# Will this change to a Trainium2 kernel pass its check?

The kernel runs 3 model parts in a row (pe, gru, lumina) on the 8 cores of one Trainium2 chip. It is written with Tile and Bass and kept as a source tree under src/, which a build step joins into one file. The check builds it, runs it in the instruction-level simulator with the race detector on, and compares the outputs with a reference. The source before the change passes.

## The change

~~~diff
--- a/src/lumina/mod.py
+++ b/src/lumina/mod.py
@@ -5,11 +5,10 @@
 def vector(k, which, c=0, count=1):
     at = KC * which + c
     return k.sb.l_mod[:, :, :].rearrange("p r j -> p (r j)")[:, at : at + count]
-def condition(k, batch, bank, free):
+def condition(k, batch, bank):
     nc, sb = k.nc, k.sb
     ps = sb.bank_bf(bank)[:, 0:KC]
     batch.done(k.pe)
-    k.pe.after(*free)
     k.act.after(k.pe, k.pe.mark(nc.tensor.transpose(ps, sb.v_cond[:, :], sb.k_ident[0:KC, 0:KC])))
     nc.scalar.copy(sb.l_c1[:, :], ps)
     k.pool.after(k.act, k.act.mark(nc.scalar.activation(out=sb.l_th[:, :], in_=ps, func=ACT.Tanh, scale=0.5)))
--- a/src/pe/attention.py
+++ b/src/pe/attention.py
@@ -5,8 +5,8 @@
 BANKS_NARROW, BANKS_WIDE, BANKS_FIRST = banks.of("max")[:1], banks.of("max")[1:2], banks.of("max_first")[::2]
 BANKS_SCORE, BANKS_OUT, BANKS_EARLY = banks.of("score"), banks.of("out"), banks.of("tile")[:2]
 JOBS = [(j, h) for j in range(len(CHUNKS)) for h in range(2)]
-WAIT, SPARE = 2, 11
-EARLY = 2
+WAIT, SPARE = -3, 11
+EARLY = 1
 LATER = (1, 3)
 class State:
     def __init__(self, k, p):
--- a/src/pe/first.py
+++ b/src/pe/first.py
@@ -52,7 +52,7 @@
         for part in project.product(self.k, self.p, n, which, line):
             part()
     def values(self, n, line):
-        project.turn_values(self.k, self.p, n, (self.k.pool, self.k.silu))
+        project.turn_values(self.k, self.p, n, (self.k.act, self.tables[2]))
         project.values(self.k, self.p, n, line)
     def spread(self, *which):
         sb, c = self.k.sb, CHUNKS[LOCAL]
@@ -77,7 +77,8 @@
         k.cols = vectors.turn(k, self.loads.late, project.BANK_SPARE)
     def condition(self):
         k = self.k
-        k.silu = mod.condition(k, self.loads.cond, project.BANK_SPARE, (k.act, max(self.tables.values())))
+        k.silu = mod.condition(k, self.loads.cond, project.BANK_SPARE)
+        self.angles.copied = k.act.n
         tables.use(k, tables.ATTENTION)
 def run(k, loads):
     f = First(k, loads)
@@ -97,64 +98,66 @@
     f.send(1, k.act)
     f.sums(2, 0, 1)
     f.root(2)
-    f.bias()
+    f.condition()
     f.scale(1)
     f.turn(1)
     f.keep(1)
     f.scale(2)
     f.turn(2)
     f.keep(2)
+    f.bias()
     f.gain()
     f.blank(2)
     f.spread()
     warm(k, project.BANK_SPARE, 3)
+    f.table()
+    f.spread(0)
     f.ready(0)
     f.product(0, K)
-    f.table()
-    f.spread(0)
     f.product(0, Q)
     f.angled(0, K)
+    f.table(0)
     f.product(0, V, k.dve)
     f.angled(0, Q)
-    f.table(0)
     f.spread(1)
+    f.blank(3, 4, 5, 6, 7)
     f.summed(0, K, k.act)
     f.summed(0, Q, k.dve)
     f.table(1)
-    f.condition()
-    f.blank(3, 4, 5, 6, 7)
     f.ready(1)
     f.product(1, K)
     f.product(1, Q)
     f.angled(1, K)
     f.summed(1, K, k.act)
     f.angled(1, Q)
+    f.product(1, V, k.dve)
     f.summed(1, Q, k.dve)
     f.blank(8, 9)
     consts.load_minus(k, loads.minus)
     vectors.load_late(k, loads.late)
-    s = attention.begin(k, f.p, f.n)
-    for part in project.product(k, f.p, 1, V, parts=4):
-        s.early(k, 1)
-        part()
     f.ready(2)
     f.product(2, K)
-    s.early(k, 1)
+    p = f.p
+    calls = lambda which, bank, free: project.product(k, p, 2, which, None, 4, bank, free)
+    part = calls(Q, project.BANKS_PRODUCT[V], lambda: p.raw[1, V])
+    s = attention.begin(k, p, f.n)
+    for i in range(2):
+        s.early(k, 1)
+        part[i]()
     f.angled(2, K)
+    part[2]()
+    part[3]()
     f.summed(2, K, k.act)
     loads.minus.done(k.pe)
-    s.early(k, 3)
+    s.early(k, 2)
     f.values(0, k.act)
     f.values(1, k.act)
-    p = f.p
     def queries():
         f.angled(2, Q)
         k.pe.after(*p.values[2])
         f.summed(2, Q, k.dve, project.BANK_SPARE)
-    calls = lambda which, bank, free: project.product(k, p, 2, which, None, 4, bank, free)
-    none = lambda: None
-    p.beside = (*calls(Q, project.BANKS_PRODUCT[V], lambda: p.raw[1, V]), none)
-    p.late = (*calls(V, project.BANK_SPARE, lambda: p.values[1]), lambda: f.values(2, k.act), queries)
+    p.beside = (*calls(V, project.BANK_SPARE, lambda: p.values[1]), lambda: None)
+    p.late = (lambda: f.values(2, k.act), lambda: None, queries)
     p.vectors = f.vectors
     return p, s
 
--- a/src/pe/layer.py
+++ b/src/pe/layer.py
@@ -17,12 +17,9 @@
     loads = Loads(k)
     k.x.open(k.pool, k.sb.x_open)
     consts.load(k, loads.consts)
-    load.x_and_weights(k, loads.x, loads.qkv)
     vectors.load_early(k, loads.early)
     tables.use(k, tables.GATES)
-    loads.qkv.done(k.sp)
-    load.angles(k, loads.angles)
-    load.condition(k, loads.cond)
+    load.x_and_weights(k, loads)
     return loads
 def run(k):
     nc, sb = k.nc, k.sb
--- a/src/pe/load.py
+++ b/src/pe/load.py
@@ -5,15 +5,15 @@
     x = k.ins["pe_x"][:, :]
     by_slot, by_block = x.rearrange("(i c b) d -> c b i d", c=CORES, b=16), x.rearrange("(i c b) d -> c i b d", c=CORES, b=16)
     return [by_slot[c, :, 0:8] for c in range(CORES)], [by_block[c, 8:10] for c in range(CORES)]
-def x_and_weights(k, tiles, weights):
-    block = lambda t: tiles[t].load(k.nc.sync, k.sb.pe_x[:, t - 1], k.ins["pe_x"][(7 + t) * P : (8 + t) * P, :])
-    weight = lambda i, name: weights.load(k.nc.sync, k.sb.w_qkv[:, i], k.ins[name][:, :].rearrange("(p k) n -> p k n", k=8))
-    tiles[0].load_own(k.nc.sync, k.sb.pe_xo[:, 0], own_rows(k)[0])
-    block(1)
-    block(2)
-    weight(1, "pe_w_k")
-    weight(0, "pe_w_q")
-    weight(2, "pe_w_v")
+def x_and_weights(k, loads):
+    loads.x[0].load_own(k.nc.sync, k.sb.pe_xo[:, 0], own_rows(k)[0])
+    loads.x[0].done(k.sp)
+    for t in (1, 2):
+        loads.x[t].load(k.nc.sync, k.sb.pe_x[:, t - 1], k.ins["pe_x"][(7 + t) * P : (8 + t) * P, :])
+    angles(k, loads.angles)
+    loads.cond.load(k.nc.sync, k.sb.v_cond[:, :], vectors.rows_of(k.ins["lumina_cond"]))
+    for i, name in ((1, "pe_w_k"), (0, "pe_w_q"), (2, "pe_w_v")):
+        loads.qkv.load(k.nc.sync, k.sb.w_qkv[:, i], k.ins[name][:, :].rearrange("(p k) n -> p k n", k=8))
 def last_rows(k, batch):
     batch.load_own(k.nc.sync, k.sb.pe_xo[0:32, 1], own_rows(k)[1])
 def angles(k, batch):
@@ -21,8 +21,6 @@
         src = k.ins[name][:, :]
         batch.load(k.nc.sync, k.sb.pe_angn2[:, i], src[1024:1280].rearrange("(t p) d -> p t d", p=P))
         batch.load(k.nc.sync, k.sb.pe_angn[:, i].rearrange("p t d -> p (t d)"), src[0:1024].rearrange("(p t) d -> p (t d)", t=8))
-def condition(k, batch):
-    batch.load(k.nc.sync, k.sb.v_cond[:, :], vectors.rows_of(k.ins["lumina_cond"]))
 def output_weights(k):
     src = k.ins["pe_w_o"][:, :].rearrange("(k p) n -> p k n", p=128)
     return [(f"w_o{i}", k.sb.w_o[:, 4 * i : 4 * i + 4], src[:, 4 * i : 4 * i + 4]) for i in range(2)]
~~~

## Review

The diff reorders src/pe/first.py, drops the wait free from mod.condition, and changes WAIT and EARLY. This look asks what First's methods wait on.

~~~text
$ cat -n src/pe/first.py | sed -n '1,80p'
1	from src.common import banks, consts, rope, tables, vectors
2	from src.common.warm import warm
3	from src.lumina import mod
4	from src.pe import attention, norm, project
5	from src.pe.config import CHUNKS, GATHERED, LOCAL, ORDER, by_block
6	from src.pe.project import K, Q, V
7	IDLE = (4, 1, 1)
8	BANKS_TILE = banks.of("tile")
9	def blank(k, i):
10	    sb, j, h = k.sb, i // 2 % 2, i % 2
11	    cols = slice(640 * j, 640 * j + 640)
12	    part, value = ((sb.pe_qa[64:128, h, cols], 0.0), (sb.pe_ka[64:128, h, cols], 1.0), (sb.pe_va[:, 5 * h : 5 * h + 5, 64:192], 1.0))[i // 4]
13	    k.pool.after(k.pool, k.pool.n)
14	    return k.pool.chain(k.nc.gpsimd.memset(part, value))
15	def gathered(table, cols):
16	    src, out = cols.rearrange("p (t i c h) -> p i c h t", t=8, i=8, c=8), []
17	    for i in GATHERED:
18	        first, blocks, at, n, _, _ = CHUNKS[i]
19	        dst = table[:, at : at + n].rearrange("p (c i h t) -> p i c h t", c=8, i=blocks, t=8)
20	        out.append((dst, src[:, first : first + blocks]))
21	    return out
22	class First:
23	    def __init__(self, k, loads):
24	        self.k, self.loads, self.n, self.p = k, loads, norm.Norm(), project.Chunks()
25	        self.angles, self.fold, self.make, self.tables = rope.Tables(k.sb.pe_angx, project.BANK_SPARE), project.Fold(), {}, {}
26	    def sums(self, t, *halves):
27	        norm.sums(self.k, self.n, t, self.loads.x[t], halves)
28	    def root(self, t):
29	        norm.root(self.k, self.n, t)
30	    def blank(self, *parts):
31	        for i in parts:
32	            self.p.blank = blank(self.k, i)
33	    def scale(self, t):
34	        norm.scale(self.k, self.n, t)
35	    def turn(self, t):
36	        norm.turn(self.k, self.n, t, BANKS_TILE[t], project.BANK_SPARE, IDLE[t])
37	    def send(self, i, line):
38	        norm.send(self.k, self.n, i, BANKS_TILE[norm.OWN], line)
39	    def keep(self, t):
40	        norm.keep(self.k, self.n, t, BANKS_TILE[t])
41	    def early(self):
42	        self.vector = vectors.turn_early(self.k, self.loads.early, project.BANKS_PRODUCT[V])
43	    def bias(self):
44	        project.fold_bias(self.k, self.fold, self.loads.qkv, self.vector)
45	    def gain(self):
46	        project.fold_gain(self.k, self.fold, self.vector)
47	    def ready(self, n):
48	        for pair in self.fold.scaled:
49	            self.k.pe.after(*pair)
50	        norm.ready(self.k, self.n, self.k.pe, ORDER[n])
51	    def product(self, n, which, line=None):
52	        for part in project.product(self.k, self.p, n, which, line):
53	            part()
54	    def values(self, n, line):
55	        project.turn_values(self.k, self.p, n, (self.k.pool, self.k.silu))
56	        project.values(self.k, self.p, n, line)
57	    def spread(self, *which):
58	        sb, c = self.k.sb, CHUNKS[LOCAL]
59	        tables = (sb.pe_cosT, sb.pe_sinT)
60	        self.loads.angles.done(self.k.pool)
61	        if which:
62	            jobs = [(sb.pe_angn[:, a], lambda cols, a=a: gathered(tables[a], cols)) for a in which]
63	        else:
64	            jobs = [(sb.pe_angn2[:, a], lambda cols, a=a: [(by_block(tables[a], c), cols.rearrange("p (i c b) -> p i c b", c=8, b=16))]) for a in range(2)]
65	        self.make[which] = self.angles.spread(self.k, jobs)
66	    def table(self, *which):
67	        mark = self.make[which]()
68	        for n in (1, 2) if which else (0,):
69	            self.tables[n] = mark
70	    def angled(self, n, which):
71	        project.angled(self.k, self.p, n, self.tables[n], which)
72	    def summed(self, n, which, line, bank=None):
73	        project.summed(self.k, self.p, n, which, line, bank)
74	    def vectors(self):
75	        k = self.k
76	        self.p.turns[2, Q].hold(k.pe)
77	        k.cols = vectors.turn(k, self.loads.late, project.BANK_SPARE)
78	    def condition(self):
79	        k = self.k
80	        k.silu = mod.condition(k, self.loads.cond, project.BANK_SPARE, (k.act, max(self.tables.values())))
~~~

Lines 25, 36, 77 and 80 put rope tables, norm.turn, late vectors and condition on project.BANK_SPARE; line 80 handed the table marks to condition as free. Hazard one: condition now runs between root(2) and turn(1), so bank sharing may be unordered. From line 36: what does norm.turn do with BANK_SPARE and IDLE, and what does it wait for?

~~~text
$ cat -n src/pe/norm.py | sed -n '1,75p'
1	from src.common import consts
2	from src.common.names import ALU, CORES, P
3	from src.common.warm import warm
4	from src.pe.config import CHUNKS, EPS, GATHERED, KC, LOCAL
5	OWN, LAST = 0, (1, 2)
6	class Norm:
7	    def __init__(self):
8	        self.sums, self.stats, self.roots, self.rows, self.turned, self.copied = {}, {}, {}, {}, {}, {}
9	def rows_of(k, t):
10	    return k.sb.pe_x[:, t - 1] if t else k.sb.pe_xo[:, 0]
11	def sums(k, s, t, x_batch, halves):
12	    x_batch.done(k.dve)
13	    for half in halves:
14	        s.sums[t] = k.dve.mark(k.nc.vector.bn_stats(k.sb.v_st[:, t, half], rows_of(k, t)[:, 512 * half : 512 * half + 512]))
15	def root(k, s, t):
16	    nc, sb, rs = k.nc, k.sb, k.sb.v_rs[:, t : t + 1]
17	    k.dve.after(k.dve, s.sums[t])
18	    s.stats[t] = k.dve.mark(nc.vector.bn_aggr(sb.v_mv[:, t], sb.v_st[:, t].rearrange("p a b -> p (a b)")))
19	    k.pool.after(k.dve, s.stats[t])
20	    k.pool.chain(nc.gpsimd.tensor_scalar_add(rs, sb.v_mv[:, t, 1:2], EPS))
21	    s.roots[t] = k.pool.mark(consts.inverse_root(k, rs, 1))
22	def scale(k, s, t):
23	    nc, sb = k.nc, k.sb
24	    k.dve.after(k.pool, s.roots[t])
25	    k.dve.after(k.dve, s.stats[t])
26	    s.rows[t] = k.dve.mark(
27	        nc.vector.tensor_scalar(out=sb.pe_hn[:, t], in0=rows_of(k, t), scalar1=sb.v_mv[:, t, 0:1], scalar2=sb.v_rs[:, t : t + 1], op0=ALU.subtract, op1=ALU.mult)
28	    )
29	def turned_rows(k, bank):
30	    return k.sb.bank_bf(bank).rearrange("p (k t) -> p k t", k=KC)
31	def turn(k, s, t, bank, spare, idle):
32	    ps = turned_rows(k, bank)
33	    warm(k, spare, idle)
34	    k.pe.after(k.dve, s.rows[t])
35	    for c in range(KC):
36	        inst = k.nc.tensor.transpose(ps[:, c], k.sb.pe_hn[:, t, c:1024:KC], k.sb.k_ident[:, :])
37	    s.turned[t] = k.pe.mark(inst)
38	def send(k, s, i, bank, line):
39	    nc, sb = k.nc, k.sb
40	    line.after(k.pe, s.turned[OWN])
41	    if i:
42	        line.after(*s.copied[OWN, i - 1])
43	    copy = nc.scalar.copy if line is k.act else nc.vector.tensor_copy
44	    first, blocks = CHUNKS[i][:2]
45	    src = turned_rows(k, bank).rearrange("p k (b i) -> p k i b", i=8)[:, :, first : first + blocks]
46	    s.copied[OWN, i] = line, line.mark(copy(sb.pe_hs[:, i].rearrange("p k (i b) -> p k i b", b=16), src))
47	    k.pool.after(*s.copied[OWN, i])
48	    k.x.gather(f"h{i}", inputs(k, i).rearrange("p r k t -> p r (k t)"), sb.pe_hs[:, i].rearrange("p k t -> p (k t)"))
49	def keep(k, s, t, bank):
50	    _, blocks, _, _, _, _ = CHUNKS[LOCAL]
51	    dst = k.sb.pe_hT2[:, :, :].rearrange("p k (c i b) -> p k i c b", c=CORES, i=blocks)[:, :, t - LAST[0]]
52	    k.act.after(k.pe, s.turned[t])
53	    s.copied[t] = k.act, k.act.mark(k.nc.scalar.copy(dst, turned_rows(k, bank).rearrange("p k (c b) -> p k c b", b=16)))
54	def inputs(k, i):
55	    return (k.sb.pe_hT0, k.sb.pe_hT1)[i][:, :, :, :]
56	def columns(k, i, c):
57	    return inputs(k, i)[:, :, c] if i in GATHERED else k.sb.pe_hT2[:, c]
58	def ready(k, s, line, i):
59	    if i in GATHERED:
60	        k.x.arrived(line, f"h{i}")
61	    for t in () if i in GATHERED else LAST:
62	        line.after(*s.copied[t])
~~~

The lines of src/pe/first.py named warm with project.BANK_SPARE and imported it from src.common.warm at line 2. The change puts condition ahead of turn(1), turn(2) and the later warm of three. This look asks what warm writes in the bank, and whether it waits for any reader of that bank.

~~~text
$ cat -n src/common/warm.py | sed -n '1,30p'
1	def warm(k, bank, count):
2	    rhs = k.sb.k_mats[:, :, :].rearrange("p a b -> p (a b)")
3	    for _ in range(count):
4	        k.nc.tensor.matmul(k.sb.bank(bank), lhsT=k.sb.k_ident[:, :], rhs=rhs, start=True, stop=True)
~~~

src/common/warm.py lines 3-4 show matmuls into the whole bank with no wait, and norm.turn line 33 issues them before the wait at line 34. Hazard one is concrete: turn(1) may overwrite the condition transpose while ACT reads. Hazards two and three: angles.copied and reordered chunk 2 queues. What did run issue before, and in which order?

~~~text
$ cat -n src/pe/first.py | sed -n '78,157p'
78	    def condition(self):
79	        k = self.k
80	        k.silu = mod.condition(k, self.loads.cond, project.BANK_SPARE, (k.act, max(self.tables.values())))
81	        tables.use(k, tables.ATTENTION)
82	def run(k, loads):
83	    f = First(k, loads)
84	    loads.consts.done(k.pe)
85	    k.blank = k.pool.chain(k.nc.gpsimd.memset(k.sb.pe_xo[:, 1], 0.0))
86	    f.blank(0, 1)
87	    f.sums(0, 0, 1)
88	    f.root(0)
89	    warm(k, project.BANK_SPARE, 3)
90	    f.early()
91	    f.sums(1, 0)
92	    f.scale(0)
93	    f.turn(0)
94	    f.send(0, k.act)
95	    f.sums(1, 1)
96	    f.root(1)
97	    f.send(1, k.act)
98	    f.sums(2, 0, 1)
99	    f.root(2)
100	    f.bias()
101	    f.scale(1)
102	    f.turn(1)
103	    f.keep(1)
104	    f.scale(2)
105	    f.turn(2)
106	    f.keep(2)
107	    f.gain()
108	    f.blank(2)
109	    f.spread()
110	    warm(k, project.BANK_SPARE, 3)
111	    f.ready(0)
112	    f.product(0, K)
113	    f.table()
114	    f.spread(0)
115	    f.product(0, Q)
116	    f.angled(0, K)
117	    f.product(0, V, k.dve)
118	    f.angled(0, Q)
119	    f.table(0)
120	    f.spread(1)
121	    f.summed(0, K, k.act)
122	    f.summed(0, Q, k.dve)
123	    f.table(1)
124	    f.condition()
125	    f.blank(3, 4, 5, 6, 7)
126	    f.ready(1)
127	    f.product(1, K)
128	    f.product(1, Q)
129	    f.angled(1, K)
130	    f.summed(1, K, k.act)
131	    f.angled(1, Q)
132	    f.summed(1, Q, k.dve)
133	    f.blank(8, 9)
134	    consts.load_minus(k, loads.minus)
135	    vectors.load_late(k, loads.late)
136	    s = attention.begin(k, f.p, f.n)
137	    for part in project.product(k, f.p, 1, V, parts=4):
138	        s.early(k, 1)
139	        part()
140	    f.ready(2)
141	    f.product(2, K)
142	    s.early(k, 1)
143	    f.angled(2, K)
144	    f.summed(2, K, k.act)
145	    loads.minus.done(k.pe)
146	    s.early(k, 3)
147	    f.values(0, k.act)
148	    f.values(1, k.act)
149	    p = f.p
150	    def queries():
151	        f.angled(2, Q)
152	        k.pe.after(*p.values[2])
153	        f.summed(2, Q, k.dve, project.BANK_SPARE)
154	    calls = lambda which, bank, free: project.product(k, p, 2, which, None, 4, bank, free)
155	    none = lambda: None
156	    p.beside = (*calls(Q, project.BANKS_PRODUCT[V], lambda: p.raw[1, V]), none)
157	    p.late = (*calls(V, project.BANK_SPARE, lambda: p.values[1]), lambda: f.values(2, k.act), queries)
~~~

Lines 99-105 run root(2), bias, scale(1), turn(1); the change puts condition in place of bias, so warm(1) follows the condition transpose on PE. From the call mod.condition at line 80: who reads the transposed bank, and does the function make PE wait for those reads before returning?

~~~text
$ cat -n src/lumina/mod.py | sed -n '1,60p'
1	from src.common import banks, vectors
2	from src.common.names import ACT, P
3	from src.lumina.config import GAIN_A, GAIN_M, KC, SHIFT_A
4	BANK = banks.of("mod")
5	def vector(k, which, c=0, count=1):
6	    at = KC * which + c
7	    return k.sb.l_mod[:, :, :].rearrange("p r j -> p (r j)")[:, at : at + count]
8	def condition(k, batch, bank, free):
9	    nc, sb = k.nc, k.sb
10	    ps = sb.bank_bf(bank)[:, 0:KC]
11	    batch.done(k.pe)
12	    k.pe.after(*free)
13	    k.act.after(k.pe, k.pe.mark(nc.tensor.transpose(ps, sb.v_cond[:, :], sb.k_ident[0:KC, 0:KC])))
14	    nc.scalar.copy(sb.l_c1[:, :], ps)
15	    k.pool.after(k.act, k.act.mark(nc.scalar.activation(out=sb.l_th[:, :], in_=ps, func=ACT.Tanh, scale=0.5)))
16	    k.pool.chain(nc.gpsimd.tensor_mul(sb.l_c0[:, :], sb.l_th[:, :], sb.l_c1[:, :]))
17	    k.pool.chain(nc.gpsimd.tensor_add(sb.l_c0[:, :], sb.l_c0[:, :], sb.l_c1[:, :]))
18	    return k.pool.chain(nc.gpsimd.tensor_scalar_mul(sb.l_silu[:, :], sb.l_c0[:, :], 0.5))
19	def chunk(k, j, silu):
20	    nc, sb = k.nc, k.sb
21	    k.pe.after(k.pool, silu)
22	    for i in range(3):
23	        k.stream.wait(k.pe, f"l_mod{i}")
24	    for c in range(KC):
25	        inst = nc.tensor.matmul(sb.bank(BANK)[:, j : j + 1], lhsT=sb.l_w_mod[:, c, j * P : (j + 1) * P], rhs=sb.l_silu[:, c : c + 1], start=(c == 0), stop=(c == KC - 1))
26	    return inst
27	def columns(k, silu, blocks):
28	    for j in blocks:
29	        inst = chunk(k, j, silu)
30	    return k.pe.mark(inst)
31	def keep(k, mark):
32	    k.dve.after(k.pe, mark)
33	    return k.dve.mark(k.nc.vector.tensor_add(k.sb.l_modown[:, :], k.sb.bank(BANK)[:, 0:9], vectors.col(k, "lumina_b_mod", 0, 9)))
34	def send(k, read, past):
35	    for line, m in (*past, (k.dve, read)):
36	        k.pool.after(line, m)
37	    k.x.gather("mod", k.sb.l_mod[:, :, :], k.sb.l_modown[:, :])
38	def gains(k):
39	    nc, sb = k.nc, k.sb
40	    k.x.arrived(k.dve, "mod")
41	    nc.vector.tensor_copy(sb.l_sh[:, :], vector(k, SHIFT_A, 0, KC))
42	    nc.vector.tensor_scalar_add(sb.l_g1[:, :], vector(k, GAIN_A, 0, KC), 1.0)
43	    return k.dve.mark(nc.vector.tensor_scalar_add(sb.l_g2[:, :], vector(k, GAIN_M, 0, KC), 1.0))
~~~

mod.condition lines 13-15 put a PE transpose, then ACT copy and Tanh of the bank; no line there makes PE wait for ACT afterwards. From project.BANK_SPARE and sb.bank_bf: do warm's whole-bank view and the KC columns share a bank, and what does k_mats amount to?

~~~text
$ grep -rnE 'BANK_SPARE|def bank|k_mats|def (after|mark|chain|done|load_own|hold)\b|"(tile|product|spare|max|max_first|score)"|KC =' src
src/pe/first.py:8:BANKS_TILE = banks.of("tile")
src/pe/first.py:25:        self.angles, self.fold, self.make, self.tables = rope.Tables(k.sb.pe_angx, project.BANK_SPARE), project.Fold(), {}, {}
src/pe/first.py:36:        norm.turn(self.k, self.n, t, BANKS_TILE[t], project.BANK_SPARE, IDLE[t])
src/pe/first.py:77:        k.cols = vectors.turn(k, self.loads.late, project.BANK_SPARE)
src/pe/first.py:80:        k.silu = mod.condition(k, self.loads.cond, project.BANK_SPARE, (k.act, max(self.tables.values())))
src/pe/first.py:89:    warm(k, project.BANK_SPARE, 3)
src/pe/first.py:110:    warm(k, project.BANK_SPARE, 3)
src/pe/first.py:153:        f.summed(2, Q, k.dve, project.BANK_SPARE)
src/pe/first.py:157:    p.late = (*calls(V, project.BANK_SPARE, lambda: p.values[1]), lambda: f.values(2, k.act), queries)
src/pe/config.py:3:KC = WIDTH // P
src/pe/project.py:6:BANKS_PRODUCT, BANKS_TURN, BANK_SPARE = [banks.of(n) for n in ("q", "k", "v")], banks.of("pair"), banks.of("spare")
src/pe/project.py:79:    ps = k.sb.bank_bf(BANK_SPARE)[:, 0:cols]
src/pe/project.py:90:    src = k.sb.bank_bf(BANK_SPARE)[:, 0:cols].rearrange("p (t h e) -> p t h e", h=2, e=64)
src/pe/attention.py:5:BANKS_NARROW, BANKS_WIDE, BANKS_FIRST = banks.of("max")[:1], banks.of("max")[1:2], banks.of("max_first")[::2]
src/pe/attention.py:6:BANKS_SCORE, BANKS_OUT, BANKS_EARLY = banks.of("score"), banks.of("out"), banks.of("tile")[:2]
src/gru/config.py:3:KC = 6
src/common/warm.py:2:    rhs = k.sb.k_mats[:, :, :].rearrange("p a b -> p (a b)")
src/common/arena.py:31:    def bank(self, first, count=1):
src/common/arena.py:33:    def bank_bf(self, first, count=1):
src/common/banks.py:3:    ("tile", (0, 1, 4), "start", "qkv", ()),
src/common/banks.py:6:    ("pair", (4, 5), "start", "qkv", ("tile",)),
src/common/banks.py:8:    ("spare", (7,), "start", "qkv", ()),
src/common/banks.py:9:    ("max", (0, 1, 2), "att", "att", ()),
src/common/banks.py:10:    ("max_first", (1, 2, 3, 4), "att", "att", ("max",)),
src/common/banks.py:11:    ("score", (3, 4, 5), "att", "att", ("max_first",)),
src/common/banks.py:13:    ("own", (1, 2), "att", "att", ("max", "max_first")),
src/common/banks.py:14:    ("mod", (0,), "att", "att", ("max",)),
src/common/lines.py:8:    def mark(self, inst):
src/common/lines.py:12:    def chain(self, inst):
src/common/lines.py:16:    def after(self, line, value):
src/common/lines.py:27:    def load_own(self, engine, out, by_rank):
src/common/lines.py:31:    def done(self, line):
src/common/consts.py:5:    ("k_mats", 0, (P, 4, P), BF, "start", "end"),
src/common/consts.py:21:    sb.k_ident, sb.k_turn, sb.k_head, sb.k_ones = (sb.k_mats[:, i] for i in range(4))
src/common/consts.py:25:    batch.load(nc.scalar, sb.k_mats[:, :, :].rearrange("p a b -> p (a b)"), packed[:, :])
src/common/rope.py:35:    def hold(self, line):
src/lumina/output.py:6:BANKS, BANKS_SUM, BANKS_NORM, BANK_SPARE = (banks.of(n) for n in ("part", "sum", "l_norm", "warm_wo2"))
src/lumina/output.py:46:        warm(k, BANK_SPARE, count)
src/lumina/plan.py:71:HEADS_USE = ("k_mats", "k_minus", "pe_y0", "g_hT", "g_w_o", "g_b_o", "g_yT", "l_qa", "l_ka", "l_va", "l_m2", "l_PT", "l_lnr", "l_rl", "l_mix", "l_w_o", "l_send", "l_recv")
src/lumina/plan.py:72:MIDDLE_USE = ("k_mats", "k_eps", "g_yT", "g_y1", "l_mod", "l_g2", "l_recv", "l_x2", "l_xT", "l_x2b", "l_c", "l_sq2", "l_rstd", "l_h2", "l_h2all")
(41 lines in all)
~~~

Spare is bank 7 at banks.py line 8, and k_mats is 4 by P columns, so warm and the transpose share that bank; likely at the same bytes. BANK_SPARE sits with rope.Tables, whose class is likely in src/common/rope.py. Which waits guard its bank, and what does angles.copied set?

~~~text
$ cat -n src/common/rope.py | sed -n '1,60p'
1	from src.common.names import P
2	class Tables:
3	    def __init__(self, wide, bank):
4	        self.wide, self.bank, self.turned, self.copied = wide, bank, 0, 0
5	    def spread(self, k, jobs):
6	        nc, at = k.nc, 0
7	        k.pool.after(k.pe, self.turned)
8	        for angles, _ in jobs:
9	            n = angles.shape[1]
10	            src = angles.unsqueeze(3).broadcast_to([P, n, 32, 2])
11	            for half in range(2):
12	                spread = k.pool.mark(nc.gpsimd.tensor_copy(self.wide[:, at : at + n, half], src))
13	            at += n
14	        return lambda: self.turn(k, jobs, spread)
15	    def turn(self, k, jobs, spread):
16	        nc, sb, at = k.nc, k.sb, 0
17	        k.pe.after(k.pool, spread)
18	        k.pe.after(k.act, self.copied)
19	        ps, todo = sb.bank_bf(self.bank), []
20	        for angles, copies in jobs:
21	            n = angles.shape[1]
22	            for t in range(at, at + n):
23	                src = self.wide[:, t].rearrange("p h i two -> p (h i two)")
24	                inst = nc.tensor.transpose(ps[:, t * P : (t + 1) * P], src, sb.k_ident[:, :])
25	            todo += copies(ps[:, at * P : (at + n) * P])
26	            at += n
27	        self.turned = k.pe.mark(inst)
28	        k.act.after(k.pe, self.turned)
29	        for dst, src in todo:
30	            self.copied = k.act.mark(nc.scalar.copy(dst, src))
31	        return self.copied
32	class Turn:
33	    def __init__(self, raw, turned, read):
34	        self.raw, self.turned, self.read = raw, turned, read
35	    def hold(self, line):
36	        for pair in self.read:
37	            line.after(*pair)
38	def products(k, raw, raw_mark, cos, sin, t1, t2, free):
39	    k.dve.after(*raw_mark)
40	    k.dve.after(k.pe, free)
41	    k.nc.vector.tensor_mul(t1, raw, cos)
42	    return k.dve.mark(k.nc.vector.tensor_mul(t2, raw, sin))
43	def add(k, mark, bank, n, t1, t2, outs):
44	    nc, sb = k.nc, k.sb
45	    ps = sb.bank(bank)[:, 0:n]
46	    k.pe.after(k.dve, mark)
47	    nc.tensor.matmul(ps, lhsT=sb.k_ident[:, :], rhs=t1, start=True, stop=False)
48	    turned = k.pe.mark(nc.tensor.matmul(ps, lhsT=sb.k_turn[:, :], rhs=t2, start=False, stop=True))
49	    read = []
50	    for rows, dst, line in outs:
51	        line.after(k.pe, turned)
52	        read.append((line, line.mark((nc.scalar.copy if line is k.act else nc.vector.tensor_copy)(dst, ps[rows]))))
53	    return Turn(mark, turned, read)
~~~

The grep pointed to src/common/lines.py for mark at line 8, chain at line 12 and after at line 16. Hazard one turns on whether PE gains any hidden wait on ACT. This look asks whether these methods put a wait on the engine only where called.

~~~text
$ cat -n src/common/lines.py | sed -n '1,50p'
1	from src.common.cores import arms
2	class Line:
3	    def __init__(self, tc, engine, name):
4	        self.e, self.name = engine, name
5	        self.sem = tc.alloc_semaphore(f"line_{name}")
6	        self.n = 0
7	        self.seen = {}
8	    def mark(self, inst):
9	        inst.then_inc(self.sem, 1)
10	        self.n += 1
11	        return self.n
12	    def chain(self, inst):
13	        value = self.mark(inst)
14	        self.after(self, value)
15	        return value
16	    def after(self, line, value):
17	        if value and self.seen.get(line.name, 0) < value:
18	            self.e.wait_ge(line.sem, value)
19	            self.seen[line.name] = value
20	class Batch:
21	    def __init__(self, tc, name):
22	        self.name, self.sem, self.n = name, tc.alloc_semaphore(f"batch_{name}"), 0
23	    def load(self, engine, out, in_):
24	        engine.dma_start(out=out, in_=in_).then_inc(self.sem, 16)
25	        self.n += 16
26	        return self
27	    def load_own(self, engine, out, by_rank):
28	        for _, rank in arms(engine):
29	            engine.dma_start(out=out, in_=by_rank[rank]).then_inc(self.sem, 16)
30	        self.n += 16
31	    def done(self, line):
32	        if line.seen.get(self.name, 0) < self.n:
33	            line.e.wait_ge(self.sem, self.n)
34	            line.seen[self.name] = self.n
~~~

rope.Tables waits on copied at line 18 before its transposes, so the assignment guards them; lines.py 16-19 add a wait only when called, so warm gets none. From arena.py lines 31-33 of the grep: are bank and bank_bf views of one raw memory?

~~~text
$ cat -n src/common/arena.py | sed -n '1,50p'
1	from src.common.names import BF, F32, P
2	from src.common.stages import STAGES
3	FIRST, END = 16512, 229344
4	BANK = 512
5	WIDTH = {BF: 2, F32: 4}
6	def row_bytes(shape, dtype):
7	    n = WIDTH[dtype]
8	    for d in shape[1:]:
9	        n *= d
10	    return n
11	def clash(a, b):
12	    (_, at_a, shape_a, type_a, from_a, to_a), (_, at_b, shape_b, type_b, from_b, to_b) = a, b
13	    bytes_meet = at_a < at_b + row_bytes(shape_b, type_b) and at_b < at_a + row_bytes(shape_a, type_a)
14	    stage = STAGES.index
15	    return bytes_meet and stage(from_a) <= stage(to_b) and stage(from_b) <= stage(to_a)
16	class Arena:
17	    def __init__(self, nc, rows):
18	        self.rows = list(rows)
19	        for i, a in enumerate(self.rows):
20	            assert a[1] % 32 == 0 and FIRST + a[1] + row_bytes(a[2], a[3]) <= END, a
21	            for b in self.rows[:i]:
22	                assert not clash(a, b), (a, b)
23	        self._whole = {}
24	        for name, at, shape, dtype, _, _ in self.rows:
25	            self._whole[name] = nc.alloc_sbuf_tensor_at(name, list(shape), dtype, offset=FIRST + at)
26	            setattr(self, name, self._whole[name])
27	        self._psum = nc.alloc_psum_tensor("psum_banks", [P, 8 * BANK], F32)
28	    def whole(self, names):
29	        shapes = {name: shape for name, _, shape, _, _, _ in self.rows}
30	        return [*(self._whole[n][tuple(slice(None) for _ in shapes[n])] for n in names), self._psum[:, :]]
31	    def bank(self, first, count=1):
32	        return self._psum[:, first * BANK : (first + count) * BANK]
33	    def bank_bf(self, first, count=1):
34	        return self.bank(first, count).bitcast(BF)
~~~

arena.py lines 27-34 make bank and bank_bf views of the same raw PSUM tensor, so warm covers the KC columns that ACT reads. From the diff's EARLY of 1: how is it used, and what do the reordered early parts pop?

~~~text
$ cat -n src/pe/attention.py | sed -n '1,80p'
1	from src.common import banks, softmax
2	from src.common.names import AXIS, P
3	from src.pe.config import CHUNKS, ORDER, SCALE, TILES
4	PIECES = ((0, 512), (512, 768))
5	BANKS_NARROW, BANKS_WIDE, BANKS_FIRST = banks.of("max")[:1], banks.of("max")[1:2], banks.of("max_first")[::2]
6	BANKS_SCORE, BANKS_OUT, BANKS_EARLY = banks.of("score"), banks.of("out"), banks.of("tile")[:2]
7	JOBS = [(j, h) for j in range(len(CHUNKS)) for h in range(2)]
8	WAIT, SPARE = 2, 11
9	EARLY = 2
10	LATER = (1, 3)
11	class State:
12	    def __init__(self, k, p):
13	        self.p = p
14	        self.narrow, self.wide, self.wide_first = (softmax.Pass(slots) for slots in (BANKS_NARROW, BANKS_WIDE, BANKS_FIRST))
15	        self.score_ring, self.early_ring = softmax.Pass(BANKS_SCORE), softmax.Pass(BANKS_EARLY)
16	        self.rows, self.scored, self.weighed, self.inverse, self.divided = {}, {}, {}, {}, {}
17	        self.first, self.maxes, row = [], [], None
18	        for i, job in enumerate(JOBS):
19	            first, second, finish = max_units(k, self, job, i < EARLY)
20	            self.first += first if i < EARLY else []
21	            units = second if i < EARLY else [unit for pair in zip(first, second) for unit in pair]
22	            at = 0 if i == 1 else 2
23	            self.maxes += [*units[:at], *([row] if row else []), *units[at:]]
24	            row = finish
25	        self.maxes += [lambda: None, row]
26	    def early(self, k, count):
27	        for _ in range(count):
28	            self.first.pop(0)()
29	def max_units(k, s, job, early):
30	    sb, nc = k.sb, k.nc
31	    j, h = job
32	    _, _, t0, n, _, _ = CHUNKS[j]
33	    tiles = n // P
34	    m, marks = sb.pe_m1[:, h, 0:tiles], []
35	    def unit(t, i):
36	        k0, width = PIECES[i]
37	        if (t, i) == (0, 0):
38	            s.p.turns[ORDER.index(j), 0].hold(k.pe)
39	        ring = ((s.early_ring if early else s.narrow), (s.wide if s.score_ring.count else s.wide_first))[i]
40	        softmax.max_unit(k, ring, sb.pe_qa[:, h, t0 + t * P : t0 + (t + 1) * P], sb.pe_ka[:, h], k0, width, sb.pe_m2[:, h, t, i : i + 1])
41	        if (t, i) == (tiles - 1, 1):
42	            k.dve.after(*ring.read[ring.count - 1])
43	            marks.append(k.dve.mark(nc.vector.reduce_max(out=m, in_=sb.pe_m2[:, h, 0:tiles], axis=AXIS.X)))
44	    def finish():
45	        s.rows[job] = k.act, softmax.max_rows(k, m, marks[0], tiles, s.narrow, sb.pe_qa[64:65, h, t0 : t0 + n], k.act)
46	    return [lambda t=t: unit(t, 0) for t in range(tiles)], [lambda t=t: unit(t, 1) for t in range(tiles)], finish
47	def units_of(job):
48	    tiles = 512 // CHUNKS[job[0]][3]
49	    return [(job, t, tiles) for t in range(0, TILES, tiles)]
50	def score(k, s, job, t, tiles):
51	    sb, (j, h) = k.sb, job
52	    _, _, t0, n, _, _ = CHUNKS[j]
53	    probs = (sb.pe_PT0, sb.pe_PT1)[h]
54	    if t == 0:
55	        k.pe.after(*s.rows[job])
56	    free = (k.pe, s.weighed.get((j - 1, h, t + tiles - 1)))
57	    keys = [sb.pe_ka[:, h, u * P : (u + 1) * P] for u in range(t, t + tiles)]
58	    s.scored[job, t] = softmax.score_unit(k, s.score_ring, sb.pe_qa[:, h, t0 : t0 + n], keys, n, SCALE, probs[:, t : t + tiles, 0:n], free)
59	def value(k, s, job, t, tiles):
60	    sb, (j, h) = k.sb, job
61	    n = CHUNKS[j][3]
62	    probs = (sb.pe_PT0, sb.pe_PT1)[h]
63	    if t == 0:
64	        k.pe.after(k.dve, s.divided.get((j - 1, h)))
65	    for u in range(t, t + tiles):
66	        s.weighed[j, h, u] = softmax.value_unit(k, sb.bank(BANKS_OUT[h])[:, 0:n], sb.pe_va[:, u, h * P : h * P + P], probs[:, u, 0:n], s.scored[job, t], u == 0, u == TILES - 1)
67	def invert(k, s, job):
68	    sb, (j, h) = k.sb, job
69	    n = CHUNKS[j][3]
70	    mine, sums = softmax.halves(h == 1)
71	    k.act.after(k.pe, s.weighed[j, h, TILES - 1])
72	    k.act.after(k.dve, s.divided.get((j - 1, h)))
73	    k.act.chain(softmax.log(k, sb.pe_ln[mine, 0:n], sb.bank(BANKS_OUT[h])[sums, 0:n]))
74	    s.inverse[job] = k.act.mark(softmax.inverse(k, sb.pe_rl[mine, 0:n], sb.pe_ln[mine, 0:n]))
75	def divide(k, s, job):
76	    sb, (j, h) = k.sb, job
77	    _, _, _, n, each, own = CHUNKS[j]
78	    mine = softmax.halves(h == 1)[0]
79	    src = sb.bank(BANKS_OUT[h])[mine, 0:n].rearrange("p (c w) -> p c w", w=each)
80	    rec = sb.pe_rl[mine, 0:n].rearrange("p (c w) -> p c w", w=each)
~~~

The arena lines settled the bank overlap. Still open from the diff: bias moved after keep(2), and products with bank and free taken from p.raw and p.values in a new order. This look asks what fold_bias and product wait on.

~~~text
$ cat -n src/pe/project.py | sed -n '1,80p'
1	from src.common import banks, rope
2	from src.common.names import ACT, P
3	from src.pe import norm
4	from src.pe.config import CHUNKS, KC, ORDER
5	Q, K, V = range(3)
6	BANKS_PRODUCT, BANKS_TURN, BANK_SPARE = [banks.of(n) for n in ("q", "k", "v")], banks.of("pair"), banks.of("spare")
7	BY_ACT = (0, 1)
8	class Fold:
9	    scaled, columns = (), 0
10	def fold_bias(k, f, weights, early):
11	    nc, sb = k.nc, k.sb
12	    weights.done(k.pe)
13	    k.pe.after(k.dve, early)
14	    ps = sb.bank(BANKS_PRODUCT[Q])
15	    for i in range(3):
16	        for c in range(KC):
17	            nc.tensor.matmul(ps[:, i : i + 1], lhsT=sb.w_qkv[:, i, c], rhs=sb.v_ba[:, c : c + 1], start=(c == 0), stop=False)
18	        inst = nc.tensor.matmul(ps[:, i : i + 1], lhsT=sb.v_bqkv[:, i], rhs=sb.k_ones[0:1, 0:1], start=False, stop=True)
19	    f.columns = k.pe.mark(inst)
20	def fold_gain(k, f, early):
21	    nc, sb = k.nc, k.sb
22	    for line in (k.act, k.dve):
23	        line.after(k.pe, f.columns)
24	        line.after(k.dve, early)
25	    nc.vector.tensor_copy(sb.v_cqk[:, :], sb.bank(BANKS_PRODUCT[Q])[:, 0:3])
26	    for c in range(KC):
27	        w, gain = sb.w_qkv[:, :, c], sb.v_gaf[:, c : c + 1]
28	        if c in BY_ACT:
29	            by_act = nc.scalar.activation(out=w, in_=w, func=ACT.Copy, scale=gain)
30	        else:
31	            by_dve = nc.vector.tensor_scalar_mul(w, w, gain)
32	    f.scaled = (k.act, k.act.mark(by_act)), (k.dve, k.dve.mark(by_dve))
33	class Chunks:
34	    def __init__(self):
35	        self.raw, self.read, self.turns, self.turned, self.values = {}, {}, {}, {}, {}
36	def raw(k, n, which):
37	    cols = CHUNKS[ORDER[n]][3]
38	    return (k.sb.pe_vb[:, n % 2] if which == V else k.sb.pe_qb[:, n % 2, which])[:, 0:cols]
39	def product(k, s, n, which, line=None, parts=1, bank=None, free=None):
40	    nc, sb, i, each = k.nc, k.sb, ORDER[n], KC // parts
41	    ps = sb.bank(BANKS_PRODUCT[which] if bank is None else bank)[:, 0 : CHUNKS[i][3]]
42	    def part(first):
43	        if n and not first:
44	            k.pe.after(*(free() if free else s.raw[n - 1, which]))
45	        for c in range(first, first + each):
46	            inst = nc.tensor.matmul(ps, lhsT=sb.w_qkv[:, which, c], rhs=norm.columns(k, i, c), start=(c == 0), stop=(c == KC - 1))
47	        if first + each == KC:
48	            out(inst)
49	    def out(inst):
50	        copier, dst, bias = line or k.act, raw(k, n, which), sb.v_cqk[:, which : which + 1]
51	        copier.after(k.pe, k.pe.mark(inst))
52	        copier.after(*s.read.get((n - 2, which), (k.act, 0)))
53	        if copier is k.act:
54	            inst = nc.scalar.activation(out=dst, in_=ps, func=ACT.Identity, bias=bias, scale=1.0)
55	        else:
56	            inst = nc.vector.tensor_scalar_add(dst, ps, bias)
57	        s.raw[n, which] = copier, copier.mark(inst)
58	    return [lambda at=at: part(at) for at in range(0, KC, each)]
59	def angled(k, s, n, tables, which):
60	    sb = k.sb
61	    _, _, t0, cols, _, _ = CHUNKS[ORDER[n]]
62	    before = s.turns.get((n - 1, which))
63	    k.dve.after(k.act, tables)
64	    s.read[n, which] = k.dve, rope.products(
65	        k, raw(k, n, which), s.raw[n, which], sb.pe_cosT[:, t0 : t0 + cols], sb.pe_sinT[:, t0 : t0 + cols],
66	        sb.pe_t1[:, which, 0:cols], sb.pe_t2[:, which, 0:cols], before.turned if before else None,
67	    )
68	def summed(k, s, n, which, line, bank=None):
69	    sb = k.sb
70	    _, _, t0, cols, _, _ = CHUNKS[ORDER[n]]
71	    dst, before = (sb.pe_qa, sb.pe_ka)[which], s.turns.get((n - 1, which))
72	    if before:
73	        before.hold(k.pe)
74	    outs = [(slice(64 * h, 64 * h + 64), dst[0:64, h, t0 : t0 + cols], line) for h in range(2)]
75	    bank = BANKS_TURN[which] if bank is None else bank
76	    s.turns[n, which] = rope.add(k, s.read[n, which][1], bank, cols, sb.pe_t1[:, which, 0:cols], sb.pe_t2[:, which, 0:cols], outs)
77	def turn_values(k, s, n, free):
78	    _, _, _, cols, _, _ = CHUNKS[ORDER[n]]
79	    ps = k.sb.bank_bf(BANK_SPARE)[:, 0:cols]
80	    k.pe.after(*free)
~~~

attention.py lines 26-28 pop early units; lines 55-58 need rows to exist before score, and project.py 10-32 shows fold_gain waiting for the fold_bias mark, so the moved bias keeps its order. From WAIT and SPARE at line 8: does -3 make score or value run before its rows or scores exist, which would stop the build?

~~~text
$ cat -n src/pe/attention.py | sed -n '80,150p'
80	    rec = sb.pe_rl[mine, 0:n].rearrange("p (c w) -> p c w", w=each)
81	    k.dve.after(k.act, s.inverse[job])
82	    s.divided[job] = k.dve.mark(k.nc.vector.tensor_mul(sb.pe_mix[mine, :, own : own + each], src, rec))
83	    if h == 1:
84	        k.pool.after(k.dve, s.divided[job])
85	        k.x.scatter(f"mix{j}", sb.pe_mixall[:, :, own : own + each], sb.pe_mix[:, :, own : own + each])
86	def begin(k, p, n):
87	    for which in range(2):
88	        p.turns[1, which].hold(k.pe)
89	    k.pe.after(k.pool, p.blank)
90	    for pair in n.copied.values():
91	        k.pe.after(*pair)
92	    return State(k, p)
93	def run(k, p, s, behind_projections, after_maxes):
94	    for n in (0, 2):
95	        p.turns[n, 1].hold(k.pe)
96	    for n, which in ((1, 0), (2, 1)):
97	        k.pe.after(*p.raw[n, which])
98	    k.pe.after(*s.early_ring.read[s.early_ring.count - 1])
99	    maxes = s.maxes
100	    units = [unit for job in JOBS for unit in units_of(job)]
101	    later, last = {}, []
102	    for call in p.beside:
103	        maxes.pop(0)()
104	        call()
105	    k.pe.after(*s.wide_first.read[s.wide_first.count - 1])
106	    beside = len(maxes)
107	    for i in range(len(units) + 2 + LATER[-1]):
108	        if i < len(units):
109	            score(k, s, *units[i])
110	        if i < len(p.late):
111	            p.late[i]()
112	        if i == len(p.late):
113	            p.vectors()
114	            behind_projections()
115	        while maxes and len(maxes) > beside - (i + 1 - WAIT) * beside / (len(units) - SPARE - WAIT):
116	            maxes.pop(0)()
117	            if not maxes:
118	                last = after_maxes()
119	        if last:
120	            last.pop(0)()
121	        if 2 <= i < len(units) + 2:
122	            job, t, tiles = units[i - 2]
123	            k.pe.after(*p.values[(1, 1, 1, 1, 2, 2, 2, 2, 0, 0)[t]])
124	            value(k, s, job, t, tiles)
125	            if t + tiles == TILES:
126	                later[i + LATER[0]] = lambda job=job: invert(k, s, job)
127	                later[i + LATER[1]] = lambda job=job: divide(k, s, job)
128	        if i in later:
129	            later[i]()
130	    return s
~~~

attention.py 93-129 show WAIT in the pacing of max units at line 115, and five beside entries still pop five entries of s.maxes, units or a finish, before the first score. Those lines show no missing producer for the first job; row timing of later jobs was not worked through. Open question for the run: does the unguarded warm on bank 7 collide with the ACT reads?

## Verdict

1. The change moves condition from after table(1) to between root(2) and scale(1), ahead of turn(1) and turn(2), and drops its wait free.
2. Before, the warm matmuls of first.py lines 89, 93, 102, 105 and 110 all preceded condition, and its free wait covered the rope table copies. Now rope.Tables is guarded the other way: angles.copied receives k.act.n, and rope.py line 18 waits for it.
3. mod.py lines 13-15: PE transposes into bank 7 (BANK_SPARE, banks.py line 8); ACT waits, then reads it twice, with copy and Tanh. PE gets no wait on ACT.
4. scale(1) is DVE work. turn(1) then calls warm at norm.py line 33, before its wait at line 34; that wait is on DVE anyway. warm.py lines 3-4 write bank 7 with no wait. arena.py lines 27-34 make both views one raw PSUM tensor, so the matmul overlaps columns 0:KC. lines.py 16-19 add no hidden wait. turn(2) and the later warm of three likewise lack one.
5. Fold order holds: project.py line 23 waits for columns. Values use table marks on ACT, later than condition.
6. Early units: 2+2 pops replace 1+1+1+1+1+3. WAIT of -3 changes the pacing at attention.py line 115. Later rows, and the load.py queue order, remain open but weigh less.
7. Heaviest risk: the PE overwrite of bank 7 against the ACT reads, which nothing orders.

Forecast: data race.

## The check

~~~text
tile_stack_pe_gru_lumina.py: 48 modules, 2307 lines
E   concourse.bass_interp.WorkerRaceCondition: Worker process crashed during simulation: 1 (exit code 1), 2 (exit code 1), 3 (exit code 1), 4 (exit code 1), 5 (exit code 1), 6 (exit code 1), 7 (exit code 1), 8 (exit code 1)
E   Worker 1 raised bass_rust.PsumBankConflict: PSUM bank conflict (core 0): Activation READ(psum_banks) and the earlier PE WRITE(psum_banks) both use PSUM bank 7, partitions 0-31, and nothing orders them: the earlier instruction is PE instruction #33 and engine Activation is only synchronized with PE instructions through #32. Two engines may not access one 2048-byte PSUM bank within the same 32-partition quadrant at the same time, reads included and whether or not their bytes overlap (here partitions 0-127 on PE and 0-127 on Activation): the bank is one single-ported RAM per partition and the hardware does not arbitrate. On trn2 the NEFF runs to completion and NRT reports TRAINIUM_NC_ERROR_TYPE_PSUM_COLLISION (NRT_EXEC_COMPLETED_WITH_ERR, code 1004), a colliding read can return corrupted data and a colliding Activation or DVE write is mostly dropped; measured for every pairing of a PE write, an Activation read or write and a DVE read or write in one block, clean across quadrants and across banks. Order the two with a semaphore wait, or put them on different banks. (neuron-cc's sched
E   Prior Instruction I-623 :  PE Matmult out=[dt.float32@psum_banks_set+3584:[[4096, 128], [1, 512]]] in=[dt.bfloat16@timed_kernel/k_mats_94_set:[[512, 128], [1, 512]], dt.bfloat16@timed_kernel/k_mats_94_set:[[512, 128], [1, 128]]] start_tensor_calc=True stop_tensor_calc=True tile_size=(128, 128) tile_position=(0, 0)  layer=timed_kernel
E   Current Instruction I-611 : ACT TensorCopy wait:S[line_pe]>=3 out=[dt.float32@timed_kernel/l_c1_190_set:[[12, 128], [1, 12]]] in=[dt.bfloat16@psum_banks_set+7168:[[8192, 128], [1, 12]]]  layer=timed_kernel
E   Prior WRITE AP: PhysicalAccessPattern(ap=[[4096, 128], [1, 512]], offset=3584, dtype=dt.float32, dynamic_ap_info=None, memref='psum_banks', memsetref='psum_banks_set', shape_register=None, bass_ap=None)
E   Current READ AP: PhysicalAccessPattern(ap=[[8192, 128], [1, 12]], offset=7168, dtype=dt.bfloat16, dynamic_ap_info=None, memref='psum_banks', memsetref='psum_banks_set', shape_register=None, bass_ap=None)
E   Prior Instruction Traceback:
E     File "test_sim_stack_pe_gru_lumina.py", line 1161, in test_tile_stack_pe_gru_lumina
E       _rtest()
E     File "test_sim_stack_pe_gru_lumina.py", line 867, in test_tile_stack_pe_gru_lumina
E       _ret = tile_stack_pe_gru_lumina_kernel(tc, ins, outs)
E     File "src/main.py:35, in tile_stack_pe_gru_lumina_kernel
E       schedule__run(k)
E     File "src/schedule.py:15, in schedule__run
E       schedule__stages(k)
E     File "src/schedule.py:21, in schedule__stages
E       y, last_product, entry, angles = pe_layer__run(k)
E     File "src/pe/layer.py:28, in pe_layer__run
E       projected, s = pe_first__run(k, loads)
E     File "src/pe/first.py:103, in pe_first__run
E       f.turn(1)
E     File "src/pe/first.py:36, in turn
E       pe_norm__turn(self.k, self.n, t, pe_first__BANKS_TILE[t], pe_project__BANK_SPARE, pe_first__IDLE[t])
E     File "src/pe/norm.py:33, in pe_norm__turn
E       common_warm__warm(k, spare, idle)
E     File "src/common/warm.py:4, in common_warm__warm
E       k.nc.tensor.matmul(k.sb.bank(bank), lhsT=k.sb.k_ident[:, :], rhs=rhs, start=True, stop=True)
E   Current Instruction Traceback:
E     File "test_sim_stack_pe_gru_lumina.py", line 1161, in test_tile_stack_pe_gru_lumina
E       _rtest()
E     File "test_sim_stack_pe_gru_lumina.py", line 867, in test_tile_stack_pe_gru_lumina
E       _ret = tile_stack_pe_gru_lumina_kernel(tc, ins, outs)
E     File "src/main.py:35, in tile_stack_pe_gru_lumina_kernel
E       schedule__run(k)
E     File "src/schedule.py:15, in schedule__run
E       schedule__stages(k)
E     File "src/schedule.py:21, in schedule__stages
E       y, last_product, entry, angles = pe_layer__run(k)
E     File "src/pe/layer.py:28, in pe_layer__run
E       projected, s = pe_first__run(k, loads)
...
E       k.silu = lumina_mod__condition(k, self.loads.cond, pe_project__BANK_SPARE)
E     File "src/lumina/mod.py:13, in lumina_mod__condition
E       nc.scalar.copy(sb.l_c1[:, :], ps)
E   (The other workers' errors are in this exception's `raised`, and on stderr.)
1 failed
~~~

## Finding the cause

The run reports a bank 7 conflict between warm in turn(1), first.py line 103, and the ACT copy at mod.py line 13, answering the open question with yes. Other accesses to bank 7 after condition may be unordered too. From the name turn_values in the changed values method: does this later user of BANK_SPARE wait for its predecessors?

~~~text
$ cat -n src/pe/project.py | sed -n '76,106p'
76	    s.turns[n, which] = rope.add(k, s.read[n, which][1], bank, cols, sb.pe_t1[:, which, 0:cols], sb.pe_t2[:, which, 0:cols], outs)
77	def turn_values(k, s, n, free):
78	    _, _, _, cols, _, _ = CHUNKS[ORDER[n]]
79	    ps = k.sb.bank_bf(BANK_SPARE)[:, 0:cols]
80	    k.pe.after(*free)
81	    k.pe.after(*s.raw[n, V])
82	    k.pe.after(*s.values.get(n - 1, (k.act, 0)))
83	    for at in range(0, cols, P):
84	        inst = k.nc.tensor.transpose(ps[:, at : at + P], raw(k, n, V)[:, at : at + P], k.sb.k_ident[:, :])
85	    s.turned[n] = k.pe.mark(inst)
86	    s.read[n, V] = k.pe, s.turned[n]
87	def values(k, s, n, line):
88	    _, _, t0, cols, _, _ = CHUNKS[ORDER[n]]
89	    tiles = slice(t0 // P, (t0 + cols) // P)
90	    src = k.sb.bank_bf(BANK_SPARE)[:, 0:cols].rearrange("p (t h e) -> p t h e", h=2, e=64)
91	    dst = k.sb.pe_va[:, tiles].rearrange("p t (q e) -> p t q e", e=64)[:, :, 0:4:3]
92	    line.after(k.pe, s.turned[n])
93	    s.values[n] = line, line.mark((k.nc.scalar.copy if line is k.act else k.nc.vector.tensor_copy)(dst, src))
~~~

project.py lines 80-93 show that each chunk's value transpose into bank 7 waits for its free mark, the raw copy and, where there is one, the previous values copy; they show no other user of the bank. From banks.of in project.py line 6: which banks do the product users hold, and can the moved Q product meet them?

~~~text
$ cat -n src/common/banks.py | sed -n '1,40p'
1	from src.common.stages import STAGES
2	ROWS = (
3	    ("tile", (0, 1, 4), "start", "qkv", ()),
4	    ("q", (2,), "start", "qkv", ()),
5	    ("k", (3,), "start", "qkv", ()),
6	    ("pair", (4, 5), "start", "qkv", ("tile",)),
7	    ("v", (6,), "start", "qkv", ()),
8	    ("spare", (7,), "start", "qkv", ()),
9	    ("max", (0, 1, 2), "att", "att", ()),
10	    ("max_first", (1, 2, 3, 4), "att", "att", ("max",)),
11	    ("score", (3, 4, 5), "att", "att", ("max_first",)),
12	    ("out", (6, 7), "att", "att", ()),
13	    ("own", (1, 2), "att", "att", ("max", "max_first")),
14	    ("mod", (0,), "att", "att", ("max",)),
15	    ("wo", (0, 1, 2, 3), "wo", "wo", ()),
16	    ("norm_b", (0, 1), "wo", "wo", ("wo",)),
17	    ("wo_b", (6,), "wo", "wo", ()),
18	    ("norm", (4, 5), "wo", "wo", ()),
19	    ("warm_wo", (3,), "wo", "wo", ("wo",)),
20	    ("up", (0, 1, 2, 3, 6, 7, 4, 5), "up", "up", ()),
21	    ("down", (0, 1, 2, 3), "down", "down", ()),
22	    ("rows0", (4, 7), "gru_out", "gru_out", ()),
23	    ("gate_rx", (0, 1), "gru", "gru", ()),
24	    ("gate_z", (2, 3), "gru", "gru", ()),
25	    ("gate_h", (4,), "gru", "gru", ()),
26	    ("state", (5, 6), "down", "gru", ()),
27	    ("warm_gru", (7,), "gru", "gru", ()),
28	    ("shift", (7, 3), "gru", "gru", ("gate_z", "warm_gru")),
29	    ("angles", (1,), "gru", "gru", ("gate_rx",)),
30	    ("late", (1, 3), "gru", "gru_out", ("gate_rx", "gate_z", "shift", "angles")),
31	    ("norm_x", (0, 2), "gru_out", "l_in", ()),
32	    ("rows1_late", (5,), "gru_out", "l_in", ()),
33	    ("down_last", (5,), "l_in", "l_in", ("rows1_late",)),
34	    ("warm_in", (3,), "l_in", "l_in", ()),
35	    ("pack", (0, 1, 2), "l_qkv", "l_qkv", ()),
36	    ("mean", (3, 4), "l_qkv", "l_qkv", ()),
37	    ("rows0_last", (5,), "l_qkv", "l_qkv", ()),
38	    ("l_v", (6, 7), "l_qkv", "l_qkv", ()),
39	    ("l_score", (0, 1, 2), "l_att", "l_att", ()),
40	    ("l_max", (3, 4, 5), "l_att", "l_att", ()),
~~~

banks.py lines 3-12 give spare bank 7 and v bank 6, and project.py lines 43-44 make the first part of the moved Q product wait for raw[1, V] before it enters bank 6. The failing pair remains warm against the ACT reads. Does a PE wait on the last ACT mark inside condition cure it and let the rest run?

The message names PSUM bank 7: PE matmul I-623, from warm in turn(1) at first.py line 103, and the ACT copy I-611 into l_c1, from condition at mod.py line 13, unordered. condition transposes into BANK_SPARE on PE and ACT reads it with copy and Tanh, mod.py lines 12-14 now. The next warm, norm.py line 33, issues a whole-bank matmul with no wait, and line 34 waits for DVE only. Moving f.condition() from after table(1) to ahead of turn(1) set it off. Setting angles.copied guards the rope transposes, which wait for that mark, but not the warm matmuls.

~~~diff
--- a/src/pe/first.py
+++ b/src/pe/first.py
@@ -79,6 +79,7 @@
         k = self.k
         k.silu = mod.condition(k, self.loads.cond, project.BANK_SPARE)
         self.angles.copied = k.act.n
+        k.pe.after(k.act, self.angles.copied)
         tables.use(k, tables.ATTENTION)
 def run(k, loads):
     f = First(k, loads)
~~~

Passes, likely. PE waits for the Tanh mark before turn(1), so its warm matmul and later warms enter bank 7 after both ACT reads. The ACT work ahead of that mark waits for PE marks already issued, so no cycle should arise. The early condition and reordered loads stay.

~~~text
tile_stack_pe_gru_lumina.py: 48 modules, 2308 lines
Relative error of output 0 in the simulator: 2.944e-03
Relative error of output 1 in the simulator: 4.073e-03
Relative error of output 2 in the simulator: 4.555e-03
1 passed
~~~

## Why

The change moves f.condition() in src/pe/first.py ahead of f.turn(1). In src/lumina/mod.py, condition transposes into PSUM bank 7 on PE, and ACT then reads that bank with a copy and a Tanh. Next on bank 7, turn(1) calls warm, whose PE matmul writes the whole bank with no wait; the wait in norm.turn comes after warm and names DVE. Setting angles.copied guards the rope transposes, not warm. The check reported a PsumBankConflict on bank 7 between that matmul and the ACT copy. Adding k.pe.after(k.act, self.angles.copied) to First.condition, and nothing else, made the kernel pass.

In these runs, the warm matmuls on bank 7 held where PE issued them before condition's transpose or after a wait for its ACT reads; the one in turn(1) failed where it came after the transpose without that wait.

Read before the verdict: src/pe/first.py:1-80, src/pe/norm.py:1-75, src/common/warm.py:1-30, src/pe/first.py:78-157, src/lumina/mod.py:1-60, src/common/rope.py:1-60, src/common/lines.py:1-50, src/common/arena.py:1-50, src/pe/attention.py:1-80, src/pe/project.py:1-80, src/pe/attention.py:80-150.
